# Will this change to a Trainium2 kernel pass its check?

The kernel runs 3 model parts in a row (lintf, moonenc, read2) on the 8 cores of one Trainium2 chip. It is written with Tile and Bass and kept as a source tree under src/, which a build step joins into one file. The check builds it, runs it in the instruction-level simulator with the race detector on, and compares the outputs with a reference. The source before the change passes.

## The change

~~~diff
--- a/src/common/stream.py
+++ b/src/common/stream.py
@@ -1,9 +1,18 @@
 from src.common.core import whole
 RING = 16
+VECTORS = 5
 class Stream:
     def __init__(self, k):
         self.k = k
         self.ring = [k.tc.alloc_semaphore(f"load{r}") for r in range(RING)]
+        self.own = [k.tc.alloc_semaphore(f"vector{r}") for r in range(VECTORS)]
+    def vectors(self, name, loads):
+        k, done = self.k, {}
+        with k.tc.tile_critical(name=name, done=done):
+            for n, (tensor, dst, src) in enumerate(loads):
+                k.nc.gpsimd.dma_start(out=dst, in_=src).then_inc(self.own[n], 16)
+                done[(self.own[n], 16)] = [tensor]
+            whole(done)
     def run(self, name, first, loads, pace=0, queues=1):
         k, done = self.k, {}
         with k.tc.tile_critical(name=name, done=done):
--- /dev/null
+++ b/src/common/warm.py
@@ -0,0 +1,14 @@
+from src.common.core import whole
+def inline(k, bank, count):
+    ident = k.const.ident
+    wide = ident[:].rearrange("p (o n) -> p o n", o=1).to_broadcast([128, 4, 128])
+    for _ in range(count):
+        put = k.nc.tensor.matmul(k.banks[bank][:].rearrange("p (o n) -> p o n", o=4), ident[:], wide, start=True, stop=True)
+    return put
+def run(k, bank, count):
+    done = {}
+    with k.tc.tile_critical(name="warm", done=done):
+        inline(k, bank, count).then_inc(k.e0, 1)
+        done[(k.e0, 1)] = [k.const.ident, k.banks[bank]]
+        whole(done)
+
--- a/src/lintf/attend.py
+++ b/src/lintf/attend.py
@@ -38,8 +38,8 @@
 def scalar(k, t):
     for i in range(6):
         norm1.evacuate(k, t, i)
-        if i in (2, 3):
-            for n in (0, 1) if i == 2 else (2, 3):
+        if i in (1, 2):
+            for n in (0, 1) if i == 1 else (2, 3):
                 fold.weights(k, t, n)
     qkv.scalar(k, t)
     for n in range(6, 12):
@@ -49,7 +49,7 @@
 def vector(k, t):
     for i in range(7):
         norm1.stats(k, t, i)
-        if i == 4:
+        if i == 5:
             for n in range(4, 8):
                 fold.weights(k, t, n)
             fold.biases(k, t)
--- a/src/lintf/finish.py
+++ b/src/lintf/finish.py
@@ -1,23 +1,28 @@
 from src.common.core import Alu, whole
 from src.lintf.config import OWN
-def run(k, t, x):
-    nc, done, c, b = k.nc, {}, k.const, k.banks
+def half(k, t, c, done):
+    nc, cols = k.nc, slice(512 * c, 512 * c + 512)
+    out = k.banks[c][:OWN, :]
+    nc.tensor.matmul(out, k.const.ones[:1, :OWN], k.const.b_mdown[:, cols], start=True, stop=False)
+    for r in range(8):
+        put = nc.tensor.matmul(out, k.const.ident[:OWN, :OWN], t.part[:, r, cols], start=False, stop=r == 7)
+    put.then_inc(k.mm, 1)
+    nc.vector.wait_ge(k.mm, 1)
+    nc.vector.tensor_tensor(t.y0[c][:], out, t.res[:, cols], op=Alu.add).then_inc(k.mm_d, 1)
+    done[(k.mm, 1)] = [t.part, k.const.ones, k.const.b_mdown, k.const.ident, k.banks[c]]
+    done[(k.mm_d, 1)] = [t.y0[c], t.res, k.banks[c]]
+def first(k, t, x):
+    done = {}
     with k.tc.tile_critical(name="lintf_finish", done=done):
-        for half in range(2):
-            cols = slice(512 * half, 512 * half + 512)
-            out = b[half][:OWN, :]
-            nc.tensor.matmul(out, c.ones[:1, :OWN], c.b_mdown[:, cols], start=True, stop=False)
-            for r in range(8):
-                put = nc.tensor.matmul(out, c.ident[:OWN, :OWN], t.part[:, r, cols], start=False, stop=r == 7)
-            put.then_inc(k.mm, 1)
-            if half == 0:
-                nc.tensor.nop().then_inc(k.pace, 1)
-            nc.vector.wait_ge(k.mm, half + 1)
-            nc.vector.tensor_tensor(t.y0[:, cols], out, t.res[:, cols], op=Alu.add).then_inc(k.mm_d, 1)
-        nc.vector.drain()
-        nc.vector.tensor_copy(x[:], t.y0[:, :416]).then_inc(k.e0, 1)
-        done[(k.mm, 2)] = [t.part, c.ones, c.b_mdown, c.ident, b[0], b[1]]
-        done[(k.mm_d, 2)] = [t.y0, t.res, b[0], b[1]]
-        done[(k.e0, 1)] = [t.y0, x]
+        half(k, t, 0, done)
+        k.nc.tensor.nop().then_inc(k.pace, 1)
+        k.nc.vector.drain()
+        k.nc.vector.tensor_copy(x[:], t.y0[0][:, :416]).then_inc(k.e0, 1)
+        done[(k.e0, 1)] = [t.y0[0], x]
+        whole(done)
+def second(k, t):
+    done = {}
+    with k.tc.tile_critical(name="lintf_rest", done=done):
+        half(k, t, 1, done)
         whole(done)
 
--- a/src/lintf/layer.py
+++ b/src/lintf/layer.py
@@ -21,13 +21,17 @@
             gain += exchange.scatter(cc, 0, t.part[16 * i:16 * i + 16], t.yp[i][:], "R (S a) n -> S a R n")
         exchange.arrived(cc, 0, gain, t.part)
 def finish(k, t, x):
-    last.run(k, t, x)
+    last.first(k, t, x)
+def rest(k, t):
+    last.second(k, t)
 def give(k, t):
-    every = k.nc.dram_tensor("y0_rows", [8, 96, 1024], BF)
+    every = k.nc.dram_tensor("y0_rows", [8, 96, 2, 512], BF)
     with exchange.open_(k, 1, every) as cc:
-        gain = exchange.gather(cc, 0, every[:], t.y0[:], "R p n -> S R p n")
+        gain = 0
+        for c in range(2):
+            gain += exchange.gather(cc, 0, every[:, :, c, :], t.y0[c][:], "R p n -> S R p n")
         exchange.arrived(cc, 0, gain, every)
-    return every
+    return every.rearrange("r p c n -> r p (c n)")
 def store(k, every, out):
     exchange.store_rows(k, every, out)
 
--- a/src/lintf/outproj.py
+++ b/src/lintf/outproj.py
@@ -1,4 +1,4 @@
-from src.common import constants, flips, norms
+from src.common import constants, flips, norms, warm
 from src.common.core import Alu, whole
 from src.lintf.config import EPS, KT, OWN
 FLIP_BANKS = (2, 3)
@@ -47,13 +47,14 @@
         multiply(k, t)
         residual(k, t)
         normalize(k, t)
+        warm.inline(k, 4, 10)
         flip(k, t)
         keep(k, t)
         norms.finish(k, done, 1, t.res)
         done[(k.mm, 2)] = [t.mixA, t.w_o, c.ones, c.b_o, b[0], b[1]]
         done[(k.mm_d, 2)] = [t.xr, t.res, b[0], b[1]]
         done[(k.e0, 1)] = [t.res, t.h2, k.norm.root, k.norm.shift]
-        done[(k.flip, 2)] = [t.h2, c.ident, b[2], b[3]]
+        done[(k.flip, 2)] = [t.h2, c.ident, b[2], b[3], b[4]]
         done[(k.flip_a, 1)] = [t.h2T[0], c.late_f, b[2]]
         done[(k.flip_d, 1)] = [t.h2T[1], c.late_f, b[3]]
         whole(done)
--- a/src/lintf/plan.py
+++ b/src/lintf/plan.py
@@ -24,13 +24,14 @@
         ("mix", "live", 13856, (128, 6, 128), BF),
         ("mixT", "live", 15392, (128, 8, 6, 16), BF),
         ("mixA", "live", 16928, (128, 8, 96), BF),
-        ("res", "live", 18464, (96, 1024), F32),
-        *((f"h2T{c}", "live", 22560 + 768 * c, (128, 4, 96), BF) for c in range(2)),
-        ("xr", "live", 24096, (96, 1024), BF),
-        ("h2", "live", 26144, (96, 1024), BF),
-        ("y0", "flip", 16384, (96, 1024), BF),
+        ("res", "live", 20128, (96, 1024), F32),
+        *((f"h2T{c}", "live", 24224 + 768 * c, (128, 4, 96), BF) for c in range(2)),
+        ("xr", "live", 25760, (96, 1024), BF),
+        ("h2", "live", 27808, (96, 1024), BF),
+        *((f"y0_{c}", "flip", 16384 + 1024 * c, (96, 512), BF) for c in range(2)),
     ])
     t.x = [getattr(t, f"x{i}") for i in range(6)]
+    t.y0 = [t.y0_0, t.y0_1]
     t.h2A, t.h2T = [t.h2A0, t.h2A1], [t.h2T0, t.h2T1]
     t.yp = [getattr(t, f"yp{i}") for i in range(6)]
     return t
--- a/src/moonenc/attend.py
+++ b/src/moonenc/attend.py
@@ -47,7 +47,7 @@
         outproj.run(k, t, l)
         mlp.run(k, t, l)
         norms.finish(k, done, 1, t.x)
-        done[(k.flip, 4)] = [t.h, t.mix, c.ident, b[5], b[7]]
+        done[(k.flip, 4)] = [t.h, t.mix, c.ident, b[5], b[6], b[7]]
         done[(k.flip_a, 2)] = [t.mT, t.hT, c.late_f, b[7]]
         done[(k.flip_d, 2)] = [t.mT, t.hT, c.late_f, b[5]]
         done[(k.mm, 1)] = [t.mT, weight(t, "w_o", l)]
--- a/src/moonenc/enter.py
+++ b/src/moonenc/enter.py
@@ -1,7 +1,7 @@
 from src.common import flips, norms
 from src.common.core import Alu, whole
 from src.moonenc import norm
-from src.moonenc.config import HEAD, HEADS, KP, KT, OWN, TURN, WIDTH
+from src.moonenc.config import AUG, HEAD, HEADS, KP, KT, OWN, PAD, TURN, WIDTH
 from src.moonenc.plan import weight
 ORDER = "kvq"
 FLIP_BANKS = (3, 4)
@@ -32,16 +32,29 @@
     hd = (t.hd_k, t.hd_q)[n]
     k.nc.tensor.wait_ge(k.top, n + 1)
     k.nc.tensor.wait_ge(k.exp, n + 1)
+    if n:
+        k.nc.tensor.wait_ge(k.e0, 1)
     blocks = [hd[:, 2 * p:2 * p + 2, :].rearrange("p h e -> p (h e)") for p in range(4)]
     flips.flip(k, FLIP_BANKS[n], blocks, OWN).then_inc(k.flip, 1)
-def keep(k, t, n):
-    src = k.half(FLIP_BANKS[n])[:, :4 * OWN].rearrange("p (k t) -> p k t", k=4)
-    k.nc.scalar.wait_ge(k.flip, 3 + n)
-    flips.copy_out(k.nc.scalar, (t.kT, t.qT)[n][:], src).then_inc(k.flip_a, 1)
+def keep_keys(k, t):
+    src = k.half(FLIP_BANKS[0])[:, :4 * OWN].rearrange("p (k t) -> p k t", k=4)
+    k.nc.scalar.wait_ge(k.flip, 3)
+    flips.copy_out(k.nc.scalar, t.kT[:], src).then_inc(k.flip_a, 1)
+def keep_queries(k, t):
+    for u, (engine, event) in enumerate(((k.nc.scalar, k.flip_a), (k.nc.vector, k.flip_d))):
+        rows = slice(PAD * u, PAD * u + PAD)
+        src = k.half(FLIP_BANKS[1])[rows, :4 * OWN].rearrange("p (k t) -> p k t", k=4)
+        engine.wait_ge(k.flip, 4)
+        flips.copy_out(engine, t.qT[rows, u::2, :], src).then_inc(event, 1)
+def clear(k, t):
+    k.nc.gpsimd.memset(t.hd_q[:, :, HEAD:AUG], 0.0).then_inc(k.e0, 1)
+    k.nc.gpsimd.wait_ge(k.mm, 3)
+    k.nc.gpsimd.memset(t.qM[:], 0.0).then_inc(k.e1, 1)
 def run(k, t, l):
     nc, done, c, b = k.nc, {}, k.const, k.banks
     with k.tc.tile_critical(name=f"moon_enter{l}", done=done):
         norm.run(k, t, "moonenc_g_a", l, 0, 0, 0)
+        clear(k, t)
         norm.ready(k, 0, 0)
         for n in range(3):
             project(k, t, l, n)
@@ -50,17 +63,20 @@
         flip(k, t, 0)
         nc.scalar.wait_ge(k.mm, 2)
         nc.scalar.copy(t.v[:, :, :HEAD], b[1][:OWN, :WIDTH].rearrange("p (h e) -> p h e", h=HEADS)).then_inc(k.val_a, 1)
-        keep(k, t, 0)
+        keep_keys(k, t)
         turn(k, t, 1)
         rest(k, t, 1)
         flip(k, t, 1)
-        keep(k, t, 1)
+        keep_queries(k, t)
         norms.finish(k, done, 1, t.x)
-        done[(k.flip, 4)] = [t.h, t.hd_k, t.hd_q, c.ident, b[3], b[4], b[5], b[7]]
+        done[(k.flip, 4)] = [t.h, t.hd_k, t.hd_q, c.ident, b[3], b[4], b[5], b[6], b[7]]
         done[(k.flip_a, 1)] = [b[7]]
         done[(k.flip_a, 2)] = [t.kT, b[3]]
         done[(k.flip_a, 3)] = [t.hT, c.late_f, t.qT, b[4]]
-        done[(k.flip_d, 1)] = [t.hT, c.late_f, b[5]]
+        done[(k.flip_d, 1)] = [b[5]]
+        done[(k.flip_d, 2)] = [t.hT, c.late_f, t.qT, b[4]]
+        done[(k.e0, 1)] = [t.hd_q]
+        done[(k.e1, 1)] = [t.qM]
         done[(k.mm, 3)] = [t.hT, *(weight(t, "w_" + n, l) for n in "qkv"), b[0], b[1], b[2]]
         done[(k.low, 2)] = [t.tab, b[0], b[2]]
         done[(k.top, 2)] = [t.turn, t.hd_k, t.hd_q]
--- a/src/moonenc/norm.py
+++ b/src/moonenc/norm.py
@@ -1,5 +1,6 @@
-from src.common import constants, flips, norms
+from src.common import constants, flips, norms, warm
 from src.moonenc.config import EPS, KP, KT, OWN
+WARM = 8
 BANKS = (7, 5)
 def run(k, t, gain, l, flipped, left_a, left_d):
     nc = k.nc
@@ -7,6 +8,7 @@
     norms.stats(k, 0, t.x[:], OWN, EPS)
     norms.shift(k, 0, OWN)
     norms.scale(k, 0, t.h[:], t.x[:], OWN)
+    warm.inline(k, 6, WARM)
     nc.tensor.wait_ge(k.scaled, 1)
     for g in range(2):
         nc.tensor.wait_ge((k.flip_a, k.flip_d)[g], (left_a, left_d)[g])
--- a/src/moonenc/plan.py
+++ b/src/moonenc/plan.py
@@ -21,11 +21,11 @@
         ("mx", "live", 13280, (96, 8, 2), F32),
         ("inv", "live", 13344, (96, 8), F32),
         ("kT", "live", 13376, (128, 4, 96), BF),
-        ("qT", "live", 14144, (128, 4, 96), BF),
-        ("qM", "live", 14912, (128, 4, 96), BF),
+        ("qT", "live", 14144, (128, 8, 96), BF),
         ("v", "live", 15680, (96, 8, 53), BF),
         ("h", "live", 16544, (96, 416), BF),
-        ("hT", "live", 17376, (128, 4, 96), BF),
+        ("hT", "live", 17696, (128, 4, 96), BF),
+        ("qM", "live", 16544, (128, 8, 96), BF),
         ("x", "live", 18464, (96, 416), F32),
         ("mix", "live", 26272, (96, 416), BF),
         ("mT", "live", 27104, (KP, 4, 96), BF),
--- a/src/moonenc/prepare.py
+++ b/src/moonenc/prepare.py
@@ -8,13 +8,14 @@
                 put = nc.gpsimd.tensor_copy(t.tab[:, j, :, e], t.raw[:, j, :])
         put.then_inc(k.e0, 1)
         nc.gpsimd.memset(t.hd_q[:], 0.0)
+        nc.gpsimd.memset(t.qT[:], 0.0)
         nc.gpsimd.memset(t.hd_k[:], 0.0)
-        nc.gpsimd.memset(t.v[:], 1.0)
-        nc.gpsimd.memset(t.hT[96:, 3, :], 1.0).then_inc(k.e1, 1)
+        nc.gpsimd.memset(t.v[:], 1.0).then_inc(k.e1, 1)
         nc.gpsimd.wait_ge(k.e1, 1)
+        nc.gpsimd.memset(t.hT[96:, 3, :], 1.0)
         nc.gpsimd.memset(t.hd_k[:, :, HEAD:HEAD + 1], 1.0).then_inc(k.e1, 1)
         done[(k.e0, 1)] = [t.tab, t.raw]
-        done[(k.e1, 2)] = [t.hd_q, t.hd_k, t.v, t.hT]
+        done[(k.e1, 2)] = [t.hd_q, t.qT, t.hd_k, t.v, t.hT]
         whole(done)
 assert KP >= 96
 
--- a/src/moonenc/scores.py
+++ b/src/moonenc/scores.py
@@ -3,11 +3,10 @@
 from src.moonenc.config import HEAD, OWN, PAD
 def multiply(k, t, n):
     p, u, half = n // 4, n % 2, n // 2 % 2
-    rows = slice(PAD * u, PAD * u + HEAD)
     if n >= 3:
         k.nc.tensor.wait_ge(k.score_d, n - 2)
     out = k.banks[n % 3][:OWN, :384].rearrange("p (r t) -> p r t", r=4)
-    k.nc.tensor.matmul(out, t.qT[rows, p, :], t.kA[rows, 4 * half:4 * half + 4, p, :], start=True, stop=True).then_inc(k.score, 1)
+    k.nc.tensor.matmul(out, t.qT[:, 2 * p + u, :], t.kA[:, 4 * half:4 * half + 4, p, :], start=True, stop=True).then_inc(k.score, 1)
     if n == 8:
         k.nc.tensor.nop().then_inc(k.pace, 1)
 def maximum(k, t, n):
@@ -25,5 +24,8 @@
     flips.flip(k, 7, [t.hd_q[:, 2 * p:2 * p + 2, :].rearrange("p h e -> p (h e)")], OWN).then_inc(k.flip, 1)
 def keep(k, t, p):
     k.nc.scalar.wait_ge(k.flip, p + 1)
-    flips.copy_out(k.nc.scalar, t.qM[:, p, :], k.half(7)[:, :OWN]).then_inc(k.flip_a, 1)
+    for u in range(2):
+        rows = slice(PAD * u, PAD * u + PAD)
+        put = flips.copy_out(k.nc.scalar, t.qM[rows, 2 * p + u, :], k.half(7)[rows, :OWN])
+    put.then_inc(k.flip_a, 1)
 
--- a/src/moonenc/weigh.py
+++ b/src/moonenc/weigh.py
@@ -1,18 +1,17 @@
 from src.common.core import Act, Alu
-from src.moonenc.config import AUG, HEAD, HEADS, OWN, PAD, SCALE
+from src.moonenc.config import AUG, HEAD, HEADS, OWN, SCALE
 def order(k, t, p):
     src = t.kA[:, :, p, :].rearrange("p r (i a) -> p i r a", i=6)
     k.nc.gpsimd.tensor_copy(t.kB[:, p].rearrange("p i (r a) -> p i r a", r=8), src).then_inc(k.e0, 1)
 def multiply(k, t, n):
     p, u, half = n // 4, n % 2, n // 2 % 2
-    rows = slice(PAD * u, PAD * u + AUG)
     k.nc.tensor.wait_ge(k.flip_a, p + 1)
     k.nc.tensor.wait_ge(k.e0, p + 1)
     if n >= 3:
         k.nc.tensor.wait_ge(k.exp, n - 2)
     for j in range(3):
         i = 3 * half + j
-        put = k.nc.tensor.matmul(k.banks[3 + n % 3][:, OWN * j:OWN * j + OWN], t.kB[rows, p, i, :], t.qM[rows, p, :],
+        put = k.nc.tensor.matmul(k.banks[3 + n % 3][:, OWN * j:OWN * j + OWN], t.kB[:, p, i, :], t.qM[:, 2 * p + u, :],
                                  start=True, stop=True)
     put.then_inc(k.mm, 1)
 def exp(k, t, n):
--- a/src/schedule.py
+++ b/src/schedule.py
@@ -1,4 +1,4 @@
-from src.common import constants, core, norms, stream
+from src.common import constants, core, norms, stream, warm
 from src.lintf import layer as lintf
 from src.lintf import plan as lintf_plan
 from src.moonenc import layer as moonenc
@@ -17,8 +17,8 @@
 def program(k, lt, mt, rt, ins, outs):
     weights = stream.Stream(k)
     tables = read2_plan.table_loads(rt, ins)
-    first = lintf_plan.first_loads(lt, ins) + constants.early_loads(k.const, ins)
-    n = weights.run("load_first", 0, first, queues=2)
+    weights.vectors("load_vectors", constants.early_loads(k.const, ins))
+    n = weights.run("load_first", 0, lintf_plan.first_loads(lt, ins), queues=2)
     pid = k.nc.sync.partition_id()
     norms.prepare(k)
     constants.prepare(k)
@@ -26,34 +26,39 @@
     small = lintf_plan.own_loads(lt, ins, pid) + constants.late_loads(k.const, ins) + moonenc_plan.angle_loads(mt, ins, pid)
     n = weights.run("load_small", n, small)
     lintf.attend_and_share(k, lt)
+    warm.run(k, 3, 14)
     constants.turn_late(k)
     lintf.project_and_share(k, lt)
+    warm.run(k, 4, 20)
     n = weights.run("load_moon0", n, moonenc_plan.mlp_loads(mt, ins, 0), pace=1)
     n = weights.run("load_table2", n, tables[2:4], pace=2)
     lintf.expand_and_share(k, lt)
     table.run(k, rt, 2)
+    moonenc_prepare.run(k, mt)
     lintf.finish(k, lt, mt.x)
     n = weights.run("load_table4", n, tables[4:], pace=3)
-    moonenc_prepare.run(k, mt)
     moonenc.enter_and_share(k, mt, 0)
+    lintf.rest(k, lt)
     table.run(k, rt, 3)
+    table.run(k, rt, 4)
     moonenc.attend(k, mt, 0)
     every = lintf.give(k, lt)
     moonenc.tail(k, mt, 0)
     n = weights.run("load_moon1", n, moonenc_plan.mlp_loads(mt, ins, 1) + tables[:2] + moonenc_plan.qkvo_loads(mt, ins, 1), pace=4)
     moonenc.enter_and_share(k, mt, 1)
-    table.run(k, rt, 4)
+    table.run(k, rt, 5)
+    table.run(k, rt, 0)
     moonenc.attend(k, mt, 1)
     moonenc.tail(k, mt, 1)
     n = weights.run("load_read", n, read2_plan.mlp_loads(rt, ins), pace=5)
     lintf.store(k, every, outs[0])
     moonenc.round_rows(k, mt)
     read2.enter_and_share(k, rt, mt.y1)
-    table.run(k, rt, 5)
+    table.run(k, rt, 1)
     read2.gate_and_share(k, rt)
-    table.run(k, rt, 0)
+    warm.run(k, 4, 8)
     read2.norm_and_share(k, rt)
-    table.run(k, rt, 1)
+    warm.run(k, 4, 12)
     every = moonenc.give(k, mt)
     read2.read_and_share(k, rt)
     moonenc.store(k, every, outs[1])
~~~

## Review

The diff widens t.qT and t.qM to eight heads and places t.qM at offset 16544, the offset of t.h, in src/moonenc/plan.py. Which tiles lie around these offsets, how large are they, and does any of them overlap another tile in the full list?

~~~text
$ cat -n src/moonenc/plan.py | sed -n '1,60p'
1	import concourse.bass as bass
2	from src.common.core import BF, F32
3	from src.moonenc.config import KP
4	def place(k):
5	    rows = [(f"w_{n}{l}", "moon", 3328 * j, (KP, 4, 416), BF) for j, n in enumerate("qkvo") for l in range(2)]
6	    for l in range(2):
7	        at = 13312 + 24960 * l
8	        rows += [
9	            (f"w_up{l}", "moon", at, (KP + 1, 4, 1664), BF),
10	            (f"w_dn{l}", "moon", at + 13312, (128, 13, 416), BF),
11	            (f"b_dn{l}", "moon", at + 24128, (1, 416), BF),
12	        ]
13	    return k.arena.place_all("moon", rows + [
14	        ("kA", "live", 0, (128, 8, 4, 96), BF),
15	        ("vA", "live", 6144, (128, 6, 8, 53), BF),
16	        ("hd_k", "live", 11232, (96, 8, 64), BF),
17	        ("hd_q", "live", 12256, (96, 8, 64), BF),
18	        ("turn", "live", 20128, (96, 4, 8, 16, 2), F32),
19	        ("kB", "live", 20128, (128, 4, 6, 128), BF),
20	        ("gT", "live", 20128, (128, 13, 96), BF),
21	        ("mx", "live", 13280, (96, 8, 2), F32),
22	        ("inv", "live", 13344, (96, 8), F32),
23	        ("kT", "live", 13376, (128, 4, 96), BF),
24	        ("qT", "live", 14144, (128, 4, 96), BF),
25	        ("qM", "live", 14912, (128, 4, 96), BF),
26	        ("v", "live", 15680, (96, 8, 53), BF),
27	        ("h", "live", 16544, (96, 416), BF),
28	        ("hT", "live", 17376, (128, 4, 96), BF),
29	        ("x", "live", 18464, (96, 416), F32),
30	        ("mix", "live", 26272, (96, 416), BF),
31	        ("mT", "live", 27104, (KP, 4, 96), BF),
32	        ("pT", "live", 27872, (128, 4, 3, 96), BF),
33	        ("tab", "live", 30528, (96, 2, 16, 2), F32),
34	        ("raw", "live", 30784, (96, 2, 16), BF),
35	        ("y1", "live", 16544, (96, 416), BF),
36	    ])
37	def weight(t, name, l):
38	    return getattr(t, f"{name}{l}")
39	def loads(t, ins, l):
40	    return qkvo_loads(t, ins, l) + mlp_loads(t, ins, l)
41	def qkvo_loads(t, ins, l):
42	    out = []
43	    for n in "kvqo":
44	        w = weight(t, f"w_{n}", l)
45	        out.append((w, w[:], ins[f"moonenc_w_{n}"][l].rearrange("(p k) n -> p k n", p=KP)))
46	    return out
47	def mlp_loads(t, ins, l):
48	    up, dn, bd = (weight(t, n, l) for n in ("w_up", "w_dn", "b_dn"))
49	    return [
50	        (up, up[:KP], ins["moonenc_w_up"][l].rearrange("(p k) n -> p k n", p=KP)),
51	        (up, up[KP:, 3, :], ins["moonenc_b_up"][l].rearrange("(o n) -> o n", o=1)),
52	        (dn, dn[:], ins["moonenc_w_down"][l].rearrange("(k p) n -> p k n", p=128)),
53	        (bd, bd[:], ins["moonenc_b_down"][l].rearrange("(o n) -> o n", o=1)),
54	    ]
55	def angle_loads(t, ins, pid):
56	    return [(t.raw, t.raw[16 * i:16 * i + 16, j, :], ins[n][bass.ds(pid * 16 + 128 * i, 16), :])
57	            for j, n in enumerate(("moonenc_cos", "moonenc_sin")) for i in range(6)]
~~~

Lines 17 to 29 answer: new t.qM (1536 bytes, 16544 to 18080) overlays t.h and part of moved t.hT; t.turn at 20128 spans 4096 bytes, exactly the new place of lintf res in the diff. Hazards named: enter may overwrite res before lintf.rest reads it; e0 or e1 counts; t.qM over t.h and t.hT. Where does src/moonenc/enter.py write t.turn?

~~~text
$ cat -n src/moonenc/enter.py | sed -n '1,72p'
1	from src.common import flips, norms
2	from src.common.core import Alu, whole
3	from src.moonenc import norm
4	from src.moonenc.config import HEAD, HEADS, KP, KT, OWN, TURN, WIDTH
5	from src.moonenc.plan import weight
6	ORDER = "kvq"
7	FLIP_BANKS = (3, 4)
8	def project(k, t, l, n):
9	    w = weight(t, "w_" + ORDER[n], l)
10	    for kk in range(KT):
11	        put = k.nc.tensor.matmul(k.banks[n][:OWN, :WIDTH], t.hT[:KP, kk, :], w[:, kk, :], start=kk == 0, stop=kk == KT - 1)
12	    put.then_inc(k.mm, 1)
13	def turn(k, t, n):
14	    nc, z = k.nc, k.banks[2 * n][:OWN, :WIDTH].rearrange("p (h e) -> p h e", h=HEADS)[:, :, :TURN]
15	    hd, shape = (t.hd_k, t.hd_q)[n], [OWN, HEADS, TURN]
16	    by = [t.turn[:, 2 * n + j].rearrange("p h d e -> p h (d e)") for j in range(2)]
17	    nc.vector.wait_ge(k.mm, 1 + 2 * n)
18	    for j in range(2):
19	        table = t.tab[:, j:j + 1].rearrange("p o d e -> p o (d e)").to_broadcast(shape)
20	        put = nc.vector.tensor_tensor(by[j], z, table, op=Alu.mult)
21	    put.then_inc(k.low, 1)
22	    nc.vector.drain()
23	    cos, sin = t.turn[:, 2 * n], t.turn[:, 2 * n + 1]
24	    out = hd[:, :, :TURN].rearrange("p h (d e) -> p h d e", e=2)
25	    nc.vector.tensor_tensor(out[:, :, :, 0], cos[:, :, :, 0], sin[:, :, :, 1], op=Alu.subtract)
26	    nc.vector.tensor_tensor(out[:, :, :, 1], cos[:, :, :, 1], sin[:, :, :, 0], op=Alu.add).then_inc(k.top, 1)
27	def rest(k, t, n):
28	    z = k.banks[2 * n][:OWN, :WIDTH].rearrange("p (h e) -> p h e", h=HEADS)
29	    k.nc.scalar.wait_ge(k.low, n + 1)
30	    k.nc.scalar.copy((t.hd_k, t.hd_q)[n][:, :, TURN:HEAD], z[:, :, TURN:]).then_inc(k.exp, 1)
31	def flip(k, t, n):
32	    hd = (t.hd_k, t.hd_q)[n]
33	    k.nc.tensor.wait_ge(k.top, n + 1)
34	    k.nc.tensor.wait_ge(k.exp, n + 1)
35	    blocks = [hd[:, 2 * p:2 * p + 2, :].rearrange("p h e -> p (h e)") for p in range(4)]
36	    flips.flip(k, FLIP_BANKS[n], blocks, OWN).then_inc(k.flip, 1)
37	def keep(k, t, n):
38	    src = k.half(FLIP_BANKS[n])[:, :4 * OWN].rearrange("p (k t) -> p k t", k=4)
39	    k.nc.scalar.wait_ge(k.flip, 3 + n)
40	    flips.copy_out(k.nc.scalar, (t.kT, t.qT)[n][:], src).then_inc(k.flip_a, 1)
41	def run(k, t, l):
42	    nc, done, c, b = k.nc, {}, k.const, k.banks
43	    with k.tc.tile_critical(name=f"moon_enter{l}", done=done):
44	        norm.run(k, t, "moonenc_g_a", l, 0, 0, 0)
45	        norm.ready(k, 0, 0)
46	        for n in range(3):
47	            project(k, t, l, n)
48	        turn(k, t, 0)
49	        rest(k, t, 0)
50	        flip(k, t, 0)
51	        nc.scalar.wait_ge(k.mm, 2)
52	        nc.scalar.copy(t.v[:, :, :HEAD], b[1][:OWN, :WIDTH].rearrange("p (h e) -> p h e", h=HEADS)).then_inc(k.val_a, 1)
53	        keep(k, t, 0)
54	        turn(k, t, 1)
55	        rest(k, t, 1)
56	        flip(k, t, 1)
57	        keep(k, t, 1)
58	        norms.finish(k, done, 1, t.x)
59	        done[(k.flip, 4)] = [t.h, t.hd_k, t.hd_q, c.ident, b[3], b[4], b[5], b[7]]
60	        done[(k.flip_a, 1)] = [b[7]]
61	        done[(k.flip_a, 2)] = [t.kT, b[3]]
62	        done[(k.flip_a, 3)] = [t.hT, c.late_f, t.qT, b[4]]
63	        done[(k.flip_d, 1)] = [t.hT, c.late_f, b[5]]
64	        done[(k.mm, 3)] = [t.hT, *(weight(t, "w_" + n, l) for n in "qkv"), b[0], b[1], b[2]]
65	        done[(k.low, 2)] = [t.tab, b[0], b[2]]
66	        done[(k.top, 2)] = [t.turn, t.hd_k, t.hd_q]
67	        done[(k.exp, 2)] = [t.hd_k, t.hd_q, b[0], b[2]]
68	        done[(k.val_a, 1)] = [t.v, b[1]]
69	        whole(done)
~~~

The diff moves lintf res to 20128, and t.turn begins at 20128 by line 18 of src/moonenc/plan.py. Which files define and call place_all, called at line 13 there?

~~~text
$ grep -rnE 'place_all|def place|class Arena|add_instruction_dep|overlap|release' src
src/common/arena.py:13:class Arena:
src/common/arena.py:20:    def place(self, name, region, at, shape, dtype):
src/common/arena.py:29:    def place_all(self, prefix, rows):
src/common/constants.py:15:def place(k):
src/common/constants.py:16:    return k.arena.place_all("const", [
src/common/norms.py:2:def place(k):
src/common/norms.py:3:    return k.arena.place_all("norm", [
src/moonenc/plan.py:4:def place(k):
src/moonenc/plan.py:13:    return k.arena.place_all("moon", rows + [
src/read2/plan.py:3:def place(k):
src/read2/plan.py:4:    t = k.arena.place_all("read", [
src/build.py:181:    def place(name):
src/lintf/plan.py:3:def place(k):
src/lintf/plan.py:4:    t = k.arena.place_all("lintf", [
~~~

Lines 13 to 26 of src/moonenc/enter.py have DVE writing all four parts of t.turn in each enter; the grep puts place_all at src/common/arena.py:29. Do lines there place both tables at literal byte offsets of one region, or does Tile assign slots that hold res until lintf.rest reads it?

~~~text
$ cat -n src/common/arena.py | sed -n '1,50p'
1	from concourse import mybir
2	BF, F32 = mybir.dt.bfloat16, mybir.dt.float32
3	SIZE = {BF: 2, F32: 4}
4	REGIONS = {
5	    "const": (0, 6400),
6	    "moon": (6400, 64512),
7	    "table": (70912, 55296),
8	    "flip": (126208, 55296),
9	    "live": (181504, 31328),
10	}
11	TOTAL = 212832
12	BANKS = 8
13	class Arena:
14	    def __init__(self, nc):
15	        self.nc, self.base, self.placed = nc, -(-nc.sbuf_base // 32) * 32, {}
16	        self.slab = nc.sbuf_tensor("slab", [128, TOTAL // 4], F32)
17	        self.slab.__enter__()
18	    def close(self):
19	        self.slab.__exit__(None, None, None)
20	    def place(self, name, region, at, shape, dtype):
21	        first, size = REGIONS[region]
22	        need = SIZE[dtype]
23	        for n in shape[1:]:
24	            need *= n
25	        assert at % 32 == 0 and at + need <= size, f"{name}: {at} + {need} bytes in {region} ({size})"
26	        assert name not in self.placed, name
27	        self.placed[name] = self.nc.alloc_sbuf_tensor_at(name, list(shape), dtype, offset=self.base + first + at)
28	        return self.placed[name]
29	    def place_all(self, prefix, rows):
30	        out = type(prefix, (), {})()
31	        for name, region, at, shape, dtype in rows:
32	            setattr(out, name, self.place(f"{prefix}_{name}", region, at, shape, dtype))
33	        return out
~~~

The arena lines place each row at its given offset; the diff moves lintf res to 20128 and splits y0 in the flip region. Which lintf tiles share the bytes of t.part, t.res and y0 that lintf.rest uses, and in which region is each?

~~~text
$ cat -n src/lintf/plan.py | sed -n '1,60p'
1	import concourse.bass as bass
2	from src.common.core import BF, F32
3	def place(k):
4	    t = k.arena.place_all("lintf", [
5	        *((f"x{i}", "table", 2048 * i, (128, 1024), BF) for i in range(6)),
6	        ("hT", "table", 12288, (128, 8, 768), BF),
7	        ("w_qkv", "table", 24576, (128, 3, 8, 128), BF),
8	        ("h", "table", 30720, (128, 3, 1024), BF),
9	        ("elu", "table", 36864, (128, 4, 384), F32),
10	        ("w_g", "table", 43008, (128, 3, 8, 128), BF),
11	        ("row", "table", 49152, (1, 1, 128), F32),
12	        ("rows", "table", 49664, (1, 2, 128), BF),
13	        ("w_o", "flip", 0, (128, 8, 1024), BF),
14	        ("w_up", "flip", 16384, (128, 8, 512), BF),
15	        ("w_dn", "flip", 24576, (128, 4, 1024), BF),
16	        *((f"h2A{c}", "flip", 32768 + 6144 * c, (128, 8, 4, 96), BF) for c in range(2)),
17	        ("hidT", "flip", 45056, (128, 4, 6, 128), BF),
18	        ("qT", "flip", 51200, (128, 768), BF),
19	        ("kT", "flip", 52736, (128, 768), BF),
20	        ("part", "flip", 0, (96, 8, 1024), BF),
21	        ("sT", "live", 0, (128, 2, 2688), BF),
22	        *((f"yp{i}", "live", 2048 * i, (128, 1024), BF) for i in range(6)),
23	        ("va", "live", 12288, (128, 6, 2, 65), BF),
24	        ("mix", "live", 13856, (128, 6, 128), BF),
25	        ("mixT", "live", 15392, (128, 8, 6, 16), BF),
26	        ("mixA", "live", 16928, (128, 8, 96), BF),
27	        ("res", "live", 18464, (96, 1024), F32),
28	        *((f"h2T{c}", "live", 22560 + 768 * c, (128, 4, 96), BF) for c in range(2)),
29	        ("xr", "live", 24096, (96, 1024), BF),
30	        ("h2", "live", 26144, (96, 1024), BF),
31	        ("y0", "flip", 16384, (96, 1024), BF),
32	    ])
33	    t.x = [getattr(t, f"x{i}") for i in range(6)]
34	    t.h2A, t.h2T = [t.h2A0, t.h2A1], [t.h2T0, t.h2T1]
35	    t.yp = [getattr(t, f"yp{i}") for i in range(6)]
36	    return t
37	def first_loads(t, ins):
38	    x = ins["lintf_x"]
39	    loads = [(t.x[i], t.x[i][:], x[128 * i:128 * i + 128, :]) for i in range(6)]
40	    for j, n in enumerate(("w_q", "w_k", "w_v")):
41	        loads.append((t.w_qkv, t.w_qkv[:, j], ins["lintf_" + n].rearrange("(p k) n -> p k n", p=128)))
42	    return loads
43	def later_loads(t, ins):
44	    loads = []
45	    for w, n, order, parts in ((t.w_o, "w_o", "(k p)", 4), (t.w_up, "w_mup", "(p k)", 2), (t.w_dn, "w_mdown", "(k p)", 2)):
46	        src = ins["lintf_" + n].rearrange(f"{order} n -> p k n", p=128)
47	        step = src.shape[1] // parts
48	        loads += [(w, w[:, c * step:(c + 1) * step, :], src[:, c * step:(c + 1) * step, :]) for c in range(parts)]
49	    return loads
50	def own_loads(t, ins, pid):
51	    return [(t.xr, t.xr[16 * i:16 * i + 16, :], ins["lintf_x"][bass.ds(pid * 16 + 128 * i, 16), :]) for i in range(6)]
~~~

Arena line 27 and lintf plan line 27 show literal offsets: moved res and t.turn fill the same live bytes 20128 to 24224, so the arena keeps no slot until lintf.rest. Does the simulator report a read of another tensor's bytes, and does Tile order tensors by bytes?

~~~text
$ grep -rnE 'overlap|stale|another tensor|uninit|unwritten|overwritten|last written' docs
(library or docs, not printed)
~~~

The arena gives no reservation for res; the wait semantics inside each critical block remain to be seen. In src/schedule.py, which calls stand between lintf.finish, moonenc.enter_and_share and the place where the diff puts lintf.rest, and how is each block ordered?

~~~text
$ cat -n src/schedule.py | sed -n '1,75p'
1	from src.common import constants, core, norms, stream
2	from src.lintf import layer as lintf
3	from src.lintf import plan as lintf_plan
4	from src.moonenc import layer as moonenc
5	from src.moonenc import plan as moonenc_plan
6	from src.moonenc import prepare as moonenc_prepare
7	from src.read2 import layer as read2
8	from src.read2 import plan as read2_plan
9	from src.read2 import table
10	def run(tc, ins, outs):
11	    k = core.Core(tc)
12	    k.const, k.norm = constants.place(k), norms.place(k)
13	    lt, mt, rt = lintf_plan.place(k), moonenc_plan.place(k), read2_plan.place(k)
14	    with tc.manual_schedule():
15	        program(k, lt, mt, rt, ins, outs)
16	    k.close()
17	def program(k, lt, mt, rt, ins, outs):
18	    weights = stream.Stream(k)
19	    tables = read2_plan.table_loads(rt, ins)
20	    first = lintf_plan.first_loads(lt, ins) + constants.early_loads(k.const, ins)
21	    n = weights.run("load_first", 0, first, queues=2)
22	    pid = k.nc.sync.partition_id()
23	    norms.prepare(k)
24	    constants.prepare(k)
25	    n = weights.run("load_lintf", n, lintf_plan.later_loads(lt, ins) + moonenc_plan.qkvo_loads(mt, ins, 0))
26	    small = lintf_plan.own_loads(lt, ins, pid) + constants.late_loads(k.const, ins) + moonenc_plan.angle_loads(mt, ins, pid)
27	    n = weights.run("load_small", n, small)
28	    lintf.attend_and_share(k, lt)
29	    constants.turn_late(k)
30	    lintf.project_and_share(k, lt)
31	    n = weights.run("load_moon0", n, moonenc_plan.mlp_loads(mt, ins, 0), pace=1)
32	    n = weights.run("load_table2", n, tables[2:4], pace=2)
33	    lintf.expand_and_share(k, lt)
34	    table.run(k, rt, 2)
35	    lintf.finish(k, lt, mt.x)
36	    n = weights.run("load_table4", n, tables[4:], pace=3)
37	    moonenc_prepare.run(k, mt)
38	    moonenc.enter_and_share(k, mt, 0)
39	    table.run(k, rt, 3)
40	    moonenc.attend(k, mt, 0)
41	    every = lintf.give(k, lt)
42	    moonenc.tail(k, mt, 0)
43	    n = weights.run("load_moon1", n, moonenc_plan.mlp_loads(mt, ins, 1) + tables[:2] + moonenc_plan.qkvo_loads(mt, ins, 1), pace=4)
44	    moonenc.enter_and_share(k, mt, 1)
45	    table.run(k, rt, 4)
46	    moonenc.attend(k, mt, 1)
47	    moonenc.tail(k, mt, 1)
48	    n = weights.run("load_read", n, read2_plan.mlp_loads(rt, ins), pace=5)
49	    lintf.store(k, every, outs[0])
50	    moonenc.round_rows(k, mt)
51	    read2.enter_and_share(k, rt, mt.y1)
52	    table.run(k, rt, 5)
53	    read2.gate_and_share(k, rt)
54	    table.run(k, rt, 0)
55	    read2.norm_and_share(k, rt)
56	    table.run(k, rt, 1)
57	    every = moonenc.give(k, mt)
58	    read2.read_and_share(k, rt)
59	    moonenc.store(k, every, outs[1])
60	    read2.finish(k, rt, outs[2])
~~~

The diff puts lintf.rest after moonenc.enter_and_share(0), whose DVE turn fills the bytes of res; line 14 opens manual_schedule. The docs grep pointed to programming-models/02-tile.md line 154 on aliased tensors. What happens there to a read after an alias was written?

~~~text
$ cat -n docs/trainium-docs/programming-models/02-tile.md | sed -n '136,182p'
(library or docs, not printed)
~~~

The same grep did not show what the simulator reports when a tensor is read after an alias overwrote it. Which lines of lib/concourse describe a check on reads of uninitialised, stale or alias-owned SBUF bytes?

~~~text
$ grep -rnE '[Uu]ninit|stale|poison|clobber|unwritten|overwritten by|another tensor|bad read|other tensor' lib/concourse
(library or docs, not printed)
~~~

By line 154 of the Tile page, for sections with done=, uses of tensors that alloc_sbuf_tensor_at put on common bytes under distinct names are ordered at the edges of a section and outside it, in the way of overlapping uses of a single tensor, so lintf.rest likely follows turn. The grep pointed to lib/concourse/timeline_sim.py:176, a check of uninitialised reads. Do its neighbours or other lines treat bytes written under another tensor's name as uninitialised for the reader?

~~~text
$ grep -rnE 'check_uninitialized|uninitialized_read|UninitializedRead|[Rr]ead of (memory|bytes|a tensor)|previous owner|alias.*(read|write)|(read|write).*alias' lib/concourse
(library or docs, not printed)
~~~

The counts of e0 and e1 in enter are still open, since the diff's clear increments both. Which lines of src increment or wait on e0, e1 or flip_d, in the files that norm.run and enter use?

~~~text
$ grep -rnE 'k\.e0|k\.e1|flip_d\b' src
src/common/core.py:7:    "flip", "flip_a", "flip_d",
src/moonenc/norm.py:12:        nc.tensor.wait_ge((k.flip_a, k.flip_d)[g], (left_a, left_d)[g])
src/moonenc/norm.py:20:        put.then_inc((k.flip_a, k.flip_d)[g], 1)
src/moonenc/norm.py:23:    k.nc.tensor.wait_ge(k.flip_d, left_d + 1)
src/moonenc/weigh.py:5:    k.nc.gpsimd.tensor_copy(t.kB[:, p].rearrange("p i (r a) -> p i r a", r=8), src).then_inc(k.e0, 1)
src/moonenc/weigh.py:10:    k.nc.tensor.wait_ge(k.e0, p + 1)
src/moonenc/enter.py:63:        done[(k.flip_d, 1)] = [t.hT, c.late_f, b[5]]
src/moonenc/outproj.py:13:        flips.copy_out(engine, t.mT[:, 2 * g:2 * g + 2, :], src).then_inc((k.flip_a, k.flip_d)[g], 1)
src/moonenc/outproj.py:15:    nc.tensor.wait_ge(k.flip_d, 1)
src/moonenc/prepare.py:9:        put.then_inc(k.e0, 1)
src/moonenc/prepare.py:13:        nc.gpsimd.memset(t.hT[96:, 3, :], 1.0).then_inc(k.e1, 1)
src/moonenc/prepare.py:14:        nc.gpsimd.wait_ge(k.e1, 1)
src/moonenc/prepare.py:15:        nc.gpsimd.memset(t.hd_k[:, :, HEAD:HEAD + 1], 1.0).then_inc(k.e1, 1)
src/moonenc/prepare.py:16:        done[(k.e0, 1)] = [t.tab, t.raw]
src/moonenc/prepare.py:17:        done[(k.e1, 2)] = [t.hd_q, t.hd_k, t.v, t.hT]
src/moonenc/attend.py:24:        done[(k.e0, 4)] = [t.kA, t.kB]
src/moonenc/attend.py:52:        done[(k.flip_d, 2)] = [t.mT, t.hT, c.late_f, b[5]]
src/read2/outnorm.py:14:        nc.vector.tensor_tensor(t.zq[:], t.z[:], t.z[:], op=Alu.mult).then_inc(k.e0, 1)
src/read2/outnorm.py:18:        nc.tensor.wait_ge(k.e0, 1)
src/read2/outnorm.py:25:        nc.scalar.activation(t.root[:], b[0][:, :OWN], Act.Ln, bias=t.eps[:], scale=1.0 / WIDTH).then_inc(k.e1, 1)
src/read2/outnorm.py:26:        nc.scalar.wait_ge(k.e1, 1)
src/read2/outnorm.py:27:        nc.scalar.activation(t.root[:], t.root[:], Act.Exp, scale=-0.5).then_inc(k.e1, 1)
src/read2/outnorm.py:28:        nc.vector.wait_ge(k.e1, 2)
src/read2/outnorm.py:30:        done[(k.e0, 1)] = [t.yA, t.xT, t.zq]
src/read2/outnorm.py:33:        done[(k.e1, 2)] = [t.root, t.eps, b[0]]
src/read2/readout.py:20:    k.nc.scalar.activation(t.alpha[:, c:c + 1], t.neg[:, c - 1:c], Act.Exp, bias=t.neg[:, c:c + 1], scale=-1.0).then_inc(k.e0, 1)
src/read2/readout.py:31:        k.nc.tensor.wait_ge(k.flip_d, n - 1)
src/read2/readout.py:39:    k.nc.vector.tensor_copy(t.PT[:, n % 3].rearrange("p v t -> p (v t)"), k.half(4 + n % 2)[:, :512]).then_inc(k.flip_d, 1)
src/read2/readout.py:43:    k.nc.tensor.wait_ge(k.flip_d, n + 1)
src/read2/readout.py:57:        nc.vector.wait_ge(k.e0, c)
src/read2/readout.py:74:    nc.vector.reciprocal(t.tiny[:, 3:4], t.st[:, 1:2]).then_inc(k.e1, 1)
src/read2/readout.py:114:    done[(k.e0, 2)] = []
src/read2/readout.py:117:    done[(k.flip_d, 12)] = [b[4], b[5]]
src/read2/readout.py:120:    done[(k.e1, 1)] = [t.st]
src/read2/merge.py:5:    nc.vector.tensor_reduce(t.tiny[:, 0:1], t.sA[:, :, 0], axis=AX.X, op=Alu.max, negate=True).then_inc(k.e0, 1)
src/read2/merge.py:6:    nc.scalar.wait_ge(k.e0, 1)
src/read2/merge.py:7:    nc.scalar.activation(t.wt[:], t.sA[:, :, 0], Act.Exp, bias=t.tiny[:, 0:1]).then_inc(k.e1, 1)
src/read2/merge.py:8:    nc.vector.wait_ge(k.e1, 1)
src/read2/merge.py:30:        done[(k.e0, 1)] = [t.sA]
src/read2/merge.py:31:        done[(k.e1, 1)] = [t.sA, t.tiny]
(67 lines in all)
~~~

The last library grep put the uninitialised-read option also at lib/concourse/bass_interp_rust.pyi:453 and named no check on aliased SBUF bytes; the src grep shows weigh.py adding e0 and enter none before the diff. Does any line there mark an aliased tensor's bytes as gone for a reader of the older tensor?

~~~text
$ grep -rnE 'belongs to|owned by|another alloc|other alloc|other name|different name|overlapping (alloc|tensor|tile|mem)|initiali[sz]ed|bytes that (a|an|another)|reuses? (its|the|their) bytes' lib/concourse
(library or docs, not printed)
~~~

Those lines show no alias rule for the older tensor's reader, so the exact detection stays open. Does the check reject the changed kernel at the DVE addition of lintf.rest that reads t.res?

## Verdict

1. The diff splits the lintf finish and calls lintf.rest after moonenc.enter_and_share for layer 0. It also moves res to live offset 20128. rest adds t.res columns 512 to 1023 on DVE.
2. src/common/arena.py line 27 places tensors at literal offsets, without a reservation. res spans 1024 * 4 = 4096 bytes, 20128 to 24224. t.turn (src/moonenc/plan.py line 18) spans 4 * 8 * 16 * 2 * 4 = 4096 bytes from 20128, in the same region.
3. Before, src/schedule.py lines 35 and 38 ran the whole finish before enter, so res was dead by then.
4. Now enter.py lines 14 to 20 write turn parts 2 and 3 for the queries. They start 2 * 8 * 16 * 2 * 4 = 2048 bytes in, where column 512 of res starts (512 * 4 = 2048). An order at the section edges (02-tile.md line 154) does not bring overwritten bytes back, so rest reads rotary products as the residual. That ordering makes a data race unlikely.
5. t.qM ends at 18080, below the ones row of moved hT (17696 + 3 * 192 = 18272); its memset waits for the third mm increment, after the projections. In the lines of enter.py and norm.py that the grep printed, e0 and e1 have no other increment.
6. Open: t.part under later table loads, the five vector semaphores, warm banks, and whether the simulator names the alias or wrong outputs show first. The overwritten res weighs most: bad read.

Forecast: bad read.

## The check

~~~text
tile_stack_lintf_moonenc_read2.py: 42 modules, 1686 lines
E   concourse.bass_interp.WorkerFailure: Worker process crashed during simulation: 1 (exit code 1), 2 (exit code 1), 3 (exit code 1), 4 (exit code 1), 5 (exit code 1), 6 (exit code 1), 7 (exit code 1), 8 (exit code 1)
E   Worker 1 raised RuntimeError: Attempt to read data for sbuf tensor timed_kernel/lintf_res_145 (id: 58) accessed memory that's potentially conflicting with
E     - timed_kernel/moon_turn_170 (debug: Some(OpDebugInfo(OpDebugInfoData { op_name: None, tensorizer_id: None, filename: Some("tile_stack_lintf_moonenc_read2.py"), lineno: Some(30), bass_funcname: Some("common_arena__Arena.place"), kernel_name: Some("test_tile_stack_lintf_moonenc_read2:timed_kernel"), 
E    [len(self.mem_ids) = 151]
E   caused by RuntimeError: in instruction I-1486: OpDebugInfo(OpDebugInfoData { op_name: None, tensorizer_id: None, filename: Some("tile_stack_lintf_moonenc_read2.py"), lineno: Some(681), bass_funcname: Some("lintf_finish__half"), kernel_name: Some("test_tile_stack_lintf_moonenc_read2:timed_kernel"), 
E   (The other workers' errors are in this exception's `raised`, and on stderr.)
1 failed
~~~

## Finding the cause

The check answered that the read of lintf_res at half was rejected because moon_turn holds its bytes. Before another home for turn is chosen, which lines of src use t.turn, lintf res, xr, h2 or h2T, and moonenc mix, mT or pT?

~~~text
$ grep -rnE 't\.(turn|res|xr|h2|h2T|mix|mT|pT|kB|gT|mixT)\b' src
src/moonenc/weigh.py:5:    k.nc.gpsimd.tensor_copy(t.kB[:, p].rearrange("p i (r a) -> p i r a", r=8), src).then_inc(k.e0, 1)
src/moonenc/weigh.py:14:        put = k.nc.tensor.matmul(k.banks[3 + n % 3][:, OWN * j:OWN * j + OWN], t.kB[:, p, i, :], t.qM[:, 2 * p + u, :],
src/moonenc/weigh.py:21:    k.nc.scalar.activation(t.pT[:, n % 4].rearrange("p i t -> p (i t)"), k.banks[3 + n % 3][:, :3 * OWN], Act.Exp, scale=SCALE).then_inc(k.exp, 1)
src/moonenc/weigh.py:27:            put = k.nc.tensor.matmul(k.banks[6][:OWN, AUG * h:AUG * h + AUG], t.pT[:, u + 2 * (i // 3), i % 3, :], t.vA[:, i, h, :],
src/moonenc/weigh.py:36:    nc.vector.tensor_tensor(t.mix[:].rearrange("p (h e) -> p h e", h=HEADS), ps[:, :, :HEAD], inv, op=Alu.mult).then_inc(k.pv_d, 1)
src/moonenc/mlp.py:16:    k.nc.scalar.activation(t.gT[:, first:last, :].rearrange("p m t -> p (m t)"), k.banks[1 + g][:, :OWN * (last - first)],
src/moonenc/mlp.py:32:            put = nc.tensor.matmul(out, t.gT[:, m, :], w[:, m, :], start=False, stop=m == 12)
src/moonenc/enter.py:16:    by = [t.turn[:, 2 * n + j].rearrange("p h d e -> p h (d e)") for j in range(2)]
src/moonenc/enter.py:23:    cos, sin = t.turn[:, 2 * n], t.turn[:, 2 * n + 1]
src/moonenc/enter.py:82:        done[(k.top, 2)] = [t.turn, t.hd_k, t.hd_q]
src/moonenc/outproj.py:9:        flips.flip(k, BANKS[g], [t.mix[:, n::KT] for n in (2 * g, 2 * g + 1)], OWN).then_inc(k.flip, 1)
src/moonenc/outproj.py:13:        flips.copy_out(engine, t.mT[:, 2 * g:2 * g + 2, :], src).then_inc((k.flip_a, k.flip_d)[g], 1)
src/moonenc/outproj.py:18:        put = nc.tensor.matmul(k.banks[0][:OWN, :WIDTH], t.mT[:, kk, :], w[:, kk, :], start=kk == 0, stop=kk == KT - 1)
src/moonenc/attend.py:24:        done[(k.e0, 4)] = [t.kA, t.kB]
src/moonenc/attend.py:25:        done[(k.mm, 16)] = [t.kB, t.qM, b[3], b[4], b[5]]
src/moonenc/attend.py:26:        done[(k.exp, 16)] = [t.pT, b[3], b[4], b[5]]
src/moonenc/attend.py:27:        done[(k.pv, 4)] = [t.pT, t.vA, b[6]]
src/moonenc/attend.py:28:        done[(k.pv_d, 1)] = [t.mix, t.inv, b[6]]
src/moonenc/attend.py:50:        done[(k.flip, 4)] = [t.h, t.mix, c.ident, b[5], b[6], b[7]]
src/moonenc/attend.py:51:        done[(k.flip_a, 2)] = [t.mT, t.hT, c.late_f, b[7]]
src/moonenc/attend.py:52:        done[(k.flip_d, 2)] = [t.mT, t.hT, c.late_f, b[5]]
src/moonenc/attend.py:53:        done[(k.mm, 1)] = [t.mT, weight(t, "w_o", l)]
src/moonenc/attend.py:54:        done[(k.mm, 5)] = [t.hT, t.gT, weight(t, "w_up", l), weight(t, "w_dn", l), weight(t, "b_dn", l), c.ones, *b[:5]]
src/moonenc/attend.py:55:        done[(k.mm_a, 3)] = [t.gT, b[1], b[2], b[3]]
src/read2/layer.py:27:    k.nc.sync.dma_start(out=out[:, :], in_=t.res[:])
src/read2/merge.py:27:        nc.scalar.copy(t.res[:, :512], b[0][:]).then_inc(k.mm_a, 1)
src/read2/merge.py:29:        nc.vector.tensor_copy(t.res[:, 512:], b[1][:, :WIDTH - 512]).then_inc(k.mm_d, 1)
src/read2/merge.py:34:        done[(k.mm_a, 1)] = [t.res, b[0]]
src/read2/merge.py:35:        done[(k.mm_d, 1)] = [t.res, b[1]]
src/lintf/mix.py:28:    mix = t.mix[:, 3 * c:3 * c + 3, :].rearrange("p i (h e) -> p i h e", h=2)
src/lintf/mix.py:36:        put = nc.tensor.transpose(bank[:, i * 128:i * 128 + 128], t.mix[:, 3 * c + i, :], k.const.ident[:])
src/lintf/mix.py:41:    dst = t.mixT[:, :, 3 * c:3 * c + 3, :].rearrange("p s i a -> p i s a")
src/lintf/layer.py:8:        gain = exchange.scatter(cc, 0, t.mixA[:], t.mixT[:].rearrange("p s i a -> p s (i a)"), "R p S t -> S p R t")
src/lintf/layer.py:13:        gains = [exchange.gather(cc, c, t.h2A[c][:], t.h2T[c][:], "R p k t -> S p R k t") for c in range(2)]
src/lintf/plan.py:35:    t.h2A, t.h2T = [t.h2A0, t.h2A1], [t.h2T0, t.h2T1]
src/lintf/plan.py:52:    return [(t.xr, t.xr[16 * i:16 * i + 16, :], ins["lintf_x"][bass.ds(pid * 16 + 128 * i, 16), :]) for i in range(6)]
src/lintf/outproj.py:17:        k.nc.vector.tensor_tensor(t.res[:, cols], k.banks[c][:OWN, :], t.xr[:, cols], op=Alu.add).then_inc(k.mm_d, 1)
src/lintf/outproj.py:19:        norms.piece(k, 0, c, t.res[:, cols], OWN)
src/lintf/outproj.py:24:    norms.scale(k, 0, t.h2[:, :512], t.res[:, :512], OWN)
src/lintf/outproj.py:26:    nc.vector.tensor_scalar(t.h2[:, 512:], t.res[:, 512:], n.root[:OWN, 0:1], n.shift[:OWN, 0:1],
(53 lines in all)
~~~

lintf.rest also reads t.part in the flip region after load_table4 is issued. Where do the read2 tiles lie, in the live region above 24224 and in the flip region at 0 to 18432?

~~~text
$ cat -n src/read2/plan.py | sed -n '1,60p'
1	from src.common.core import BF, F32
2	from src.read2.config import GROUP, GROUPS, PAIRS
3	def place(k):
4	    t = k.arena.place_all("read", [
5	        *((f"tab{q}", "table", 9216 * q, (128, 8, 576), BF) for q in range(PAIRS)),
6	        *((f"wide{q}", "flip", 9216 * q, (128, 4, 1024), BF) for q in range(PAIRS)),
7	        *((f"last{q}", "flip", 9216 * q + 8192, (128, 512), BF) for q in range(PAIRS)),
8	        ("P", "moon", 0, (128, 3, 512), BF),
9	        ("PT", "moon", 3072, (128, 3, 4, 128), BF),
10	        ("acc", "moon", 6144, (128, 576), F32),
11	        ("o", "moon", 8448, (128, 576), BF),
12	        ("diag", "moon", 9600, (128, 8, 128), BF),
13	        ("w_gu", "moon", 13312, (128, 5, 2, 192), BF),
14	        ("w_dn", "moon", 17152, (96, 2, 640), BF),
15	        ("x2", "moon", 19712, (16, 2, 640), BF),
16	        ("sq", "moon", 22272, (16, 576), F32),
17	        ("xT", "moon", 24576, (128, 10, 16), BF),
18	        ("xA", "moon", 24896, (128, 8, 10, 16), BF),
19	        ("sg", "moon", 27456, (96, 256), F32),
20	        ("hid", "moon", 28480, (96, 2, 128), BF),
21	        ("yT", "moon", 28992, (128, 8, 5, 16), BF),
22	        ("yA", "moon", 30272, (128, 8, 5, 16), BF),
23	        ("z", "moon", 31552, (128, 5, 16), F32),
24	        ("zq", "moon", 31872, (128, 5, 16), BF),
25	        ("root", "moon", 32032, (128, 16), F32),
26	        ("hT", "moon", 32096, (128, 5, 16), BF),
27	        ("hA", "moon", 32256, (128, 8, 5, 16), BF),
28	        ("hf", "moon", 33536, (128, 5, 128), BF),
29	        ("mx", "moon", 34816, (128, GROUPS), F32),
30	        ("sums", "moon", 34880, (128, GROUPS), F32),
31	        ("neg", "moon", 34944, (128, 4), F32),
32	        ("alpha", "moon", 34976, (128, 4), F32),
33	        ("st", "moon", 35008, (128, 2), F32),
34	        ("sA", "moon", 35040, (128, 8, 2), F32),
35	        ("wt", "moon", 35104, (128, 8), F32),
36	        ("tiny", "moon", 35136, (128, 4), F32),
37	        ("ss", "moon", 35168, (16, 2), F32),
38	        ("eps", "moon", 35200, (128, 1), F32),
39	        ("oA", "moon", 38272, (128, 8, 576), BF),
40	        ("res", "moon", 47488, (128, 576), BF),
41	    ])
42	    for name in ("tab", "wide", "last"):
43	        setattr(t, name, [getattr(t, f"{name}{q}") for q in range(PAIRS)])
44	    return t
45	def mlp_loads(t, ins):
46	    out = []
47	    for j, n in enumerate(("w_gate", "w_up")):
48	        src = ins["read2_" + n]
49	        out.append((t.w_gu, t.w_gu[:, :4, j, :], src[:512].rearrange("(k p) n -> p k n", p=128)))
50	        out.append((t.w_gu, t.w_gu[:64, 4, j, :], src[512:]))
51	    src = ins["read2_w_down"].rearrange("(k p) n -> p k n", p=96)
52	    return out + [(t.w_dn, t.w_dn[:, :, :576], src), (t.w_dn, t.w_dn[:, :, 576:], src[:, :, 512:])]
53	def table_loads(t, ins):
54	    rows = 2 * GROUP
55	    return [(t.tab[q], t.tab[q][:], ins["read2_table"][rows * q:rows * q + rows].rearrange("(p b) n -> p b n", p=128)) for q in range(PAIRS)]
~~~

The diff changed src/lintf/plan.py and src/ now holds it. Which lintf tiles lie at 24224 to 28320 of the live region now, beside the moved res, in exact offsets?

~~~text
$ cat -n src/lintf/plan.py | sed -n '13,38p'
13	        ("w_o", "flip", 0, (128, 8, 1024), BF),
14	        ("w_up", "flip", 16384, (128, 8, 512), BF),
15	        ("w_dn", "flip", 24576, (128, 4, 1024), BF),
16	        *((f"h2A{c}", "flip", 32768 + 6144 * c, (128, 8, 4, 96), BF) for c in range(2)),
17	        ("hidT", "flip", 45056, (128, 4, 6, 128), BF),
18	        ("qT", "flip", 51200, (128, 768), BF),
19	        ("kT", "flip", 52736, (128, 768), BF),
20	        ("part", "flip", 0, (96, 8, 1024), BF),
21	        ("sT", "live", 0, (128, 2, 2688), BF),
22	        *((f"yp{i}", "live", 2048 * i, (128, 1024), BF) for i in range(6)),
23	        ("va", "live", 12288, (128, 6, 2, 65), BF),
24	        ("mix", "live", 13856, (128, 6, 128), BF),
25	        ("mixT", "live", 15392, (128, 8, 6, 16), BF),
26	        ("mixA", "live", 16928, (128, 8, 96), BF),
27	        ("res", "live", 20128, (96, 1024), F32),
28	        *((f"h2T{c}", "live", 24224 + 768 * c, (128, 4, 96), BF) for c in range(2)),
29	        ("xr", "live", 25760, (96, 1024), BF),
30	        ("h2", "live", 27808, (96, 1024), BF),
31	        *((f"y0_{c}", "flip", 16384 + 1024 * c, (96, 512), BF) for c in range(2)),
32	    ])
33	    t.x = [getattr(t, f"x{i}") for i in range(6)]
34	    t.y0 = [t.y0_0, t.y0_1]
35	    t.h2A, t.h2T = [t.h2A0, t.h2A1], [t.h2T0, t.h2T1]
36	    t.yp = [getattr(t, f"yp{i}") for i in range(6)]
37	    return t
38	def first_loads(t, ins):
~~~

The diff widened qT at its old offset, widened and moved qM, and moved hT in src/moonenc/plan.py. Which moonenc tiles lie in bytes 24224 to 28320 of live now, where a 4096-byte turn could stand behind res?

~~~text
$ cat -n src/moonenc/plan.py | sed -n '13,37p'
13	    return k.arena.place_all("moon", rows + [
14	        ("kA", "live", 0, (128, 8, 4, 96), BF),
15	        ("vA", "live", 6144, (128, 6, 8, 53), BF),
16	        ("hd_k", "live", 11232, (96, 8, 64), BF),
17	        ("hd_q", "live", 12256, (96, 8, 64), BF),
18	        ("turn", "live", 20128, (96, 4, 8, 16, 2), F32),
19	        ("kB", "live", 20128, (128, 4, 6, 128), BF),
20	        ("gT", "live", 20128, (128, 13, 96), BF),
21	        ("mx", "live", 13280, (96, 8, 2), F32),
22	        ("inv", "live", 13344, (96, 8), F32),
23	        ("kT", "live", 13376, (128, 4, 96), BF),
24	        ("qT", "live", 14144, (128, 8, 96), BF),
25	        ("v", "live", 15680, (96, 8, 53), BF),
26	        ("h", "live", 16544, (96, 416), BF),
27	        ("hT", "live", 17696, (128, 4, 96), BF),
28	        ("qM", "live", 16544, (128, 8, 96), BF),
29	        ("x", "live", 18464, (96, 416), F32),
30	        ("mix", "live", 26272, (96, 416), BF),
31	        ("mT", "live", 27104, (KP, 4, 96), BF),
32	        ("pT", "live", 27872, (128, 4, 3, 96), BF),
33	        ("tab", "live", 30528, (96, 2, 16, 2), F32),
34	        ("raw", "live", 30784, (96, 2, 16), BF),
35	        ("y1", "live", 16544, (96, 416), BF),
36	    ])
37	def weight(t, name, l):
~~~

The diff reordered the calls. In what order do finish, prepare, enter_and_share, rest, the table calls and attend stand in src/schedule.py now, between which a moved turn would be live?

~~~text
$ cat -n src/schedule.py | sed -n '26,66p'
26	    small = lintf_plan.own_loads(lt, ins, pid) + constants.late_loads(k.const, ins) + moonenc_plan.angle_loads(mt, ins, pid)
27	    n = weights.run("load_small", n, small)
28	    lintf.attend_and_share(k, lt)
29	    warm.run(k, 3, 14)
30	    constants.turn_late(k)
31	    lintf.project_and_share(k, lt)
32	    warm.run(k, 4, 20)
33	    n = weights.run("load_moon0", n, moonenc_plan.mlp_loads(mt, ins, 0), pace=1)
34	    n = weights.run("load_table2", n, tables[2:4], pace=2)
35	    lintf.expand_and_share(k, lt)
36	    table.run(k, rt, 2)
37	    moonenc_prepare.run(k, mt)
38	    lintf.finish(k, lt, mt.x)
39	    n = weights.run("load_table4", n, tables[4:], pace=3)
40	    moonenc.enter_and_share(k, mt, 0)
41	    lintf.rest(k, lt)
42	    table.run(k, rt, 3)
43	    table.run(k, rt, 4)
44	    moonenc.attend(k, mt, 0)
45	    every = lintf.give(k, lt)
46	    moonenc.tail(k, mt, 0)
47	    n = weights.run("load_moon1", n, moonenc_plan.mlp_loads(mt, ins, 1) + tables[:2] + moonenc_plan.qkvo_loads(mt, ins, 1), pace=4)
48	    moonenc.enter_and_share(k, mt, 1)
49	    table.run(k, rt, 5)
50	    table.run(k, rt, 0)
51	    moonenc.attend(k, mt, 1)
52	    moonenc.tail(k, mt, 1)
53	    n = weights.run("load_read", n, read2_plan.mlp_loads(rt, ins), pace=5)
54	    lintf.store(k, every, outs[0])
55	    moonenc.round_rows(k, mt)
56	    read2.enter_and_share(k, rt, mt.y1)
57	    table.run(k, rt, 1)
58	    read2.gate_and_share(k, rt)
59	    warm.run(k, 4, 8)
60	    read2.norm_and_share(k, rt)
61	    warm.run(k, 4, 12)
62	    every = moonenc.give(k, mt)
63	    read2.read_and_share(k, rt)
64	    moonenc.store(k, every, outs[1])
65	    read2.finish(k, rt, outs[2])
~~~

Line 18 of src/moonenc/plan.py still puts turn at 20128; there, mix, mT and part of pT share 24224 to 28320 with part of kB, and lintf h2T, xr and part of h2 lie there too. Does the kernel pass once turn starts at 24224, behind res?

The message says that lintf_res is read in lintf_finish__half while moon_turn holds its bytes. In src/lintf/plan.py line 27 the change puts res at live offset 20128, the offset of turn in src/moonenc/plan.py line 18; both take 4096 bytes. src/schedule.py line 40 runs moonenc.enter_and_share, whose turn writes all four parts, before lintf.rest at line 41 adds the second half of res. The late rest, a call that the change added, needs res to outlive enter. Offset 24224 follows res. There lie lintf h2T, xr and part of h2, used in the earlier exchange and projection, and parts of moonenc kB and pT, with mix, written in attend, and mT, written in src/moonenc/outproj.py, all after turn has been consumed. Offset 24224 + 4096 = 28320 stays below tab at 30528.

~~~diff
--- a/src/moonenc/plan.py
+++ b/src/moonenc/plan.py
@@ -15,7 +15,7 @@
         ("vA", "live", 6144, (128, 6, 8, 53), BF),
         ("hd_k", "live", 11232, (96, 8, 64), BF),
         ("hd_q", "live", 12256, (96, 8, 64), BF),
-        ("turn", "live", 20128, (96, 4, 8, 16, 2), F32),
+        ("turn", "live", 24224, (96, 4, 8, 16, 2), F32),
         ("kB", "live", 20128, (128, 4, 6, 128), BF),
         ("gT", "live", 20128, (128, 13, 96), BF),
         ("mx", "live", 13280, (96, 8, 2), F32),
~~~

The build likely accepts the new offset, since turn ends at 28320 of 31328 bytes. The read of res in lintf.rest then finds bytes written through res, and the check likely passes on all 8 cores with outputs that match the reference.

~~~text
tile_stack_lintf_moonenc_read2.py: 42 modules, 1686 lines
Relative error of output 0 in the simulator: 3.072e-03
Relative error of output 1 in the simulator: 3.531e-03
Relative error of output 2 in the simulator: 9.107e-03
1 passed
~~~

## Why

src/lintf/plan.py put res at live offset 20128, where src/moonenc/plan.py put turn; each takes 4096 bytes. The change also split the lintf finish, and src/schedule.py called lintf.rest after moonenc.enter_and_share for layer 0. In that enter DVE wrote turn; rest then read res columns 512 to 1023, the bytes of turn parts 2 and 3. The failing run named lintf_res, read in lintf_finish__half, and moon_turn; the message does not name the half, but the call order points to the second. With only turn moved to 24224, the check passed. The runs did not try the new call order or the move of res alone.

For res and turn, partly shared bytes held in the source before the change, where the whole finish preceded enter; fully shared bytes failed where rest followed enter; separate bytes held in that order.

Read before the verdict: src/moonenc/plan.py:1-60, src/moonenc/enter.py:1-72, src/common/arena.py:1-50, src/lintf/plan.py:1-60, src/schedule.py:1-75, docs/trainium-docs/programming-models/02-tile.md:136-182.
